# Will this change to a Trainium2 kernel pass its check?

The kernel runs 3 model parts in a row (tinystar, lstm, stablelm) on the 8 cores of one Trainium2 chip. It is written with Tile and Bass and kept as a source tree under src/, which a build step joins into one file. The check builds it, runs it in the instruction-level simulator with the race detector on, and compares the outputs with a reference. The source before the change passes.

## The change

~~~diff
--- a/src/duet.py
+++ b/src/duet.py
@@ -40,21 +40,21 @@
     def pieces(self):
         low, high = (0, 1), (2, 3)
         return (
-            (self.pump(2), self.second_drive, self.own_inputs(0), self.by_step(2), self.by_step(3), self.drive(1, low)),
-            (self.pump(2), self.own_inputs(1), self.drive(1, high), self.turn(5)),
-            (self.pump(2), self.project(0), self.first_rows, self.by_step(4), self.by_step(5), self.drive(2, low)),
-            (self.pump(2), self.own_inputs(2), self.drive(2, high), self.statistics, self.turn(5)),
-            (self.pump(2), self.by_step(6), self.by_step(7), self.drive(3, low), self.turned),
-            (self.pump(2), self.own_inputs(3), self.drive(3, high), self.qkv(0), self.turn(3)),
-            (self.pump(2), self.project(1), self.qkv(1)),
-            (self.pump(2), self.project(2), self.qkv(2), self.rotate),
+            (self.pump(2), self.second_drive, self.own_inputs(0), self.turn(3)),
+            (self.pump(2), self.by_step(2), self.by_step(3), self.own_inputs(1), self.drive(1, low), self.drive(1, high), self.turn(1)),
+            (self.pump(2), self.by_step(4), self.project(0), self.first_rows, self.turn(4)),
+            (self.pump(2), self.by_step(5), self.own_inputs(2), self.drive(2, low), self.drive(2, high), self.statistics, self.turn(1)),
+            (self.pump(2), self.turned, self.by_step(6), self.qkv(0), self.turn(1)),
+            (self.pump(2), self.by_step(7), self.own_inputs(3), self.drive(3, low), self.drive(3, high), self.turn(1)),
+            (self.pump(2), self.project(1), self.qkv(1), self.turn(1)),
+            (self.pump(2), self.project(2), self.qkv(2), self.rotate, self.turn(1)),
         )
     def sends(self):
         ls, sl, gather = self.ls, self.sl, self.exchange.gather
         inputs = lambda n: lambda: start.send_inputs(ls, self.exchange, n)
         rows = lambda i: lambda: self.outputs.rows(self.exchange, ls, i)
         tokens = lambda: self.outputs.tokens(self.exchange, ls)
-        return ((inputs(4),), (inputs(5),), (lambda: gather(sl.x[:], ls.first[:]), inputs(6)), (inputs(7),), (rows(0),), (), (rows(1),),
+        return ((inputs(2), inputs(3)), (inputs(4),), (lambda: gather(sl.x[:], ls.first[:]), inputs(5)), (inputs(6),), (inputs(7), rows(0)), (), (rows(1),),
                 (rows(2), tokens))
     def run(self, x, outputs):
         self.outputs = outputs
--- a/src/lstm/config.py
+++ b/src/lstm/config.py
@@ -5,5 +5,5 @@
 GATES = (0, 1, 3, 2)
 IN, FORGET, OUT, CELL = range(4)
 PITCH = 256
-EARLY = 4
+EARLY = 2
 
--- a/src/lstm/start.py
+++ b/src/lstm/start.py
@@ -21,9 +21,9 @@
         s.done(s.dve, p.y0, arena.pairs[3])
         s.done(s.pe, p.y0, c.ident, arena.pairs[3])
     for n in range(EARLY):
-        send_inputs(p, exchange, n, hold=n == 1)
-def send_inputs(p, exchange, n, hold=False):
-    exchange.gather(p.xt[n][:], p.xsend[:, n].rearrange("p f b -> p (f b)"), hold=hold)
+        send_inputs(p, exchange, n)
+def send_inputs(p, exchange, n):
+    exchange.gather(p.xt[n][:], p.xsend[:, n].rearrange("p f b -> p (f b)"))
 def start_state(lanes, arena, c, p):
     nc = lanes.nc
     with Section(lanes, "start_state") as s:
~~~

## Review

Nothing of duet.py is printed yet beyond the change, which moves sends and drives between pieces, lowers EARLY and drops hold. The question is how the pieces and the sends of src/duet.py are consumed, and what turn, drive, by_step, own_inputs and turned each do.

~~~text
$ cat -n src/duet.py | sed -n '1,80p'
1	from src.common import norm
2	from src.common.order import Section
3	from src.common.types import Act
4	from src.lstm import cell, project, start, steps
5	from src.stablelm import attend, heads, load, output
6	class Duet:
7	    def __init__(self, lanes, arena, c, ls, sl, keys, stream, exchange):
8	        self.lanes, self.arena, self.c, self.ls, self.sl, self.stream, self.exchange = lanes, arena, c, ls, sl, stream, exchange
9	        self.keys = keys
10	        self.own = [lanes.dma(f"own{i}") for i in range(5)]
11	    def turn(self, n):
12	        return lambda s: self.keys.turn(s, n)
13	    def pump(self, n):
14	        return lambda s: self.stream.pump(s, n)
15	    def drive(self, i, quarters, step=(0, 1)):
16	        return lambda s: cell.drive(s, self.arena, self.c, self.ls, i, quarters, step)
17	    def second_drive(self, s):
18	        s.pe.wait(s.dve, s.dve.n)
19	        self.drive(0, range(4), (1,))(s)
20	    def by_step(self, n):
21	        return lambda s: s.give(("inputs", n // 2), s.dve, cell.by_step(s, s.dve, self.ls, n // 2, n % 2))
22	    def own_inputs(self, i):
23	        def piece(s):
24	            s.sp.wait(s.dve, s.dve.n)
25	            project.own_columns(s, self.c, self.ls, i, self.own[i])
26	        return piece
27	    def project(self, i):
28	        return lambda s: project.pair(s, self.arena, self.c, self.ls, i, 7)
29	    def first_rows(self, s):
30	        project.first_rows(s, self.arena, self.c, self.ls, 6)
31	    def statistics(self, s):
32	        heads.statistics(s, self.sl)
33	        load.own_input(s, self.c, self.sl, self.own[4])
34	    def turned(self, s):
35	        heads.turned(s, self.arena, self.c, self.sl)
36	    def qkv(self, part):
37	        return lambda s: heads.project(s, self.arena, self.c, self.sl, part)
38	    def rotate(self, s):
39	        heads.rotate(s, self.sl)
40	    def pieces(self):
41	        low, high = (0, 1), (2, 3)
42	        return (
43	            (self.pump(2), self.second_drive, self.own_inputs(0), self.by_step(2), self.by_step(3), self.drive(1, low)),
44	            (self.pump(2), self.own_inputs(1), self.drive(1, high), self.turn(5)),
45	            (self.pump(2), self.project(0), self.first_rows, self.by_step(4), self.by_step(5), self.drive(2, low)),
46	            (self.pump(2), self.own_inputs(2), self.drive(2, high), self.statistics, self.turn(5)),
47	            (self.pump(2), self.by_step(6), self.by_step(7), self.drive(3, low), self.turned),
48	            (self.pump(2), self.own_inputs(3), self.drive(3, high), self.qkv(0), self.turn(3)),
49	            (self.pump(2), self.project(1), self.qkv(1)),
50	            (self.pump(2), self.project(2), self.qkv(2), self.rotate),
51	        )
52	    def sends(self):
53	        ls, sl, gather = self.ls, self.sl, self.exchange.gather
54	        inputs = lambda n: lambda: start.send_inputs(ls, self.exchange, n)
55	        rows = lambda i: lambda: self.outputs.rows(self.exchange, ls, i)
56	        tokens = lambda: self.outputs.tokens(self.exchange, ls)
57	        return ((inputs(4),), (inputs(5),), (lambda: gather(sl.x[:], ls.first[:]), inputs(6)), (inputs(7),), (rows(0),), (), (rows(1),),
58	                (rows(2), tokens))
59	    def run(self, x, outputs):
60	        self.outputs = outputs
61	        lanes, arena, c, ls, sl = self.lanes, self.arena, self.c, self.ls, self.sl
62	        start.turned(lanes, arena, c, ls, x, self.exchange)
63	        with Section(lanes, "wait") as s:
64	            self.keys.turn(s, 4)
65	        start.start_state(lanes, arena, c, ls)
66	        for n, (pieces, sends) in enumerate(zip(self.pieces(), self.sends())):
67	            steps.run(lanes, arena, c, ls, n, self.exchange, self.turn(5), pieces, sends)
68	            if n == 3:
69	                norm.power(lanes, c, sl, self.exchange.cc.last_trigger)
70	        with Section(lanes, "queries") as s:
71	            s.act.mark(lanes.nc.scalar.activation(c.spark[:], c.minus_half[:], Act.Exp))
72	            s.done(s.act, c.spark, c.minus_half)
73	            self.stream.pump(s, len(self.stream.loads) - self.stream.sent)
74	            heads.spread(s, self.arena, self.c, self.sl)
75	        self.decode()
76	        outputs.rows(self.exchange, ls, 3)
77	        outputs.store_tokens()
78	        for i in range(4):
79	            outputs.store_rows(i)
80	        for half in range(2):
~~~

The pieces and sends are run one pair per step by steps.run. The question is in what order steps.run places pieces and sends.

~~~text
$ cat -n src/lstm/steps.py | sed -n '1,25p'
1	from src.common.order import Section
2	from src.lstm import cell
3	def run(lanes, arena, c, p, n, exchange, wait, pieces, after):
4	    i, t = divmod(n, 2)
5	    with Section(lanes, f"step{n}") as s:
6	        if n == 0:
7	            state = p.h0t
8	            first, ready = cell.back(s, arena, p, 0, 0, state)
9	            wait(s)
10	            ready, _ = (cell.by_step(s, s.dve, p, 0, k) for k in range(2))
11	            s.pe.wait(s.dve, ready)
12	            cell.drive(s, arena, c, p, 0, range(4), (0,))
13	            first = ready = s.pe.n
14	            s.done(s.pe, state)
15	        else:
16	            state = p.state[(n - 1) // 2]
17	            first, ready = cell.back(s, arena, p, i, t, state[:, (n - 1) % 2])
18	            s.hand(s.pe, state)
19	        cell.advance(s, arena, p, i, t, ready)
20	        s.sp.wait(s.pe, first)
21	        for piece in pieces:
22	            piece(s)
23	    exchange.gather(p.state[i][:, t], p.send[t][:])
24	    for piece in after:
25	        piece()
~~~

The pieces are given to a Section from order.py with done and give. The question is how Section orders engines and what give records.

~~~text
$ cat -n src/common/order.py | sed -n '1,67p'
1	class Lane:
2	    def __init__(self, engine, sem):
3	        self.engine, self.sem, self.n, self.seen = engine, sem, 0, {}
4	    def mark(self, inst, by=1):
5	        inst.then_inc(self.sem, by)
6	        self.n += by
7	        return self.n
8	    def wait(self, other, n):
9	        if n > self.seen.get(other, 0):
10	            self.engine.wait_ge(other.sem, n)
11	            self.seen[other] = n
12	    def wait_self(self):
13	        self.wait(self, self.n)
14	class Lanes:
15	    def __init__(self, tc):
16	        nc = tc.nc
17	        self.tc, self.nc = tc, nc
18	        self.pe = Lane(nc.tensor, tc.alloc_semaphore("lane_pe"))
19	        self.act = Lane(nc.scalar, tc.alloc_semaphore("lane_act"))
20	        self.dve = Lane(nc.vector, tc.alloc_semaphore("lane_dve"))
21	        self.pool = Lane(nc.gpsimd, tc.alloc_semaphore("lane_pool"))
22	        self.sp = Lane(nc.sync, None)
23	        self.dmas = []
24	    def dma(self, name):
25	        lane = Lane(None, self.tc.alloc_semaphore(name))
26	        self.dmas.append(lane)
27	        return lane
28	class Section:
29	    def __init__(self, lanes, name):
30	        self.lanes, self.name, self.keys, self.credits, self.arrivals = lanes, name, {}, {}, {}
31	        self.ends, self.hands = {}, []
32	        self.pe, self.act, self.dve, self.pool, self.sp = lanes.pe, lanes.act, lanes.dve, lanes.pool, lanes.sp
33	    def _all(self):
34	        return [self.pe, self.act, self.dve, self.pool, self.sp, *self.lanes.dmas]
35	    def __enter__(self):
36	        for lane in self._all():
37	            lane.n, lane.seen = 0, {}
38	        self.guard = self.lanes.tc.tile_critical(name=self.name, done=self.keys)
39	        self.guard.__enter__()
40	        return self
41	    def done(self, lane, *tensors):
42	        self.ends.setdefault(lane, {}).update((t.name, t) for t in tensors)
43	    def hand(self, lane, *tensors, skip=0):
44	        self.hands.append((lane, lane.n + skip, tensors))
45	    def give(self, what, lane, n=None):
46	        self.credits.setdefault(what, []).append((lane, lane.n if n is None else n))
47	    def claim(self, lane, *what):
48	        for one in what:
49	            for other, n in self.credits.pop(one, ()):
50	                lane.wait(other, n)
51	    def arrived(self, lane, tensor):
52	        for dma, n in self.arrivals.get(tensor.name, ()):
53	            lane.wait(dma, n)
54	    def load(self, lane, out, in_, *tensors, engine=None, run=None):
55	        cap = {"max_dma_last_dim": run} if run else {}
56	        n = lane.mark((engine or self.lanes.nc.sync).dma_start(out=out, in_=in_, **cap), 16)
57	        if tensors:
58	            self.done(lane, *tensors)
59	        return n
60	    def __exit__(self, *args):
61	        if args[0] is None:
62	            for lane, n, tensors in self.hands:
63	                self.keys.setdefault((lane.sem, min(n, lane.n)), []).extend(t[:] for t in tensors)
64	            for lane in self._all():
65	                if lane.n:
66	                    self.keys.setdefault((lane.sem, lane.n), []).extend(t[:] for t in self.ends.get(lane, {}).values())
67	        return self.guard.__exit__(*args)
~~~

The drives and by_step of duet.py call into cell.py. The question is which banks and tiles drive and by_step read and write, and with which waits.

~~~text
$ cat -n src/lstm/cell.py | sed -n '1,60p'
1	from src.common import moves
2	from src.common.types import P, Act, Alu
3	from src.lstm.config import CELL, FORGET, FT, IN, KT, OUT, PITCH, SEQS
4	def gates_of(arena, i):
5	    return arena.bank(2 * (i % 2), 2)
6	def fold(s, p):
7	    both = p.w_in[:, 0:2, :]
8	    s.dve.mark(s.lanes.nc.vector.tensor_tensor(both, both, p.w_in[:, FT:KT, :], Alu.add))
9	    s.done(s.dve, p.w_in)
10	def by_step(s, lane, p, i, t):
11	    src = p.xt[2 * i + t]
12	    view = src[:].rearrange("p r (f b) -> p f b r", f=FT)
13	    n = moves.copy(s, lane, p.xs[i][:, t].rearrange("p f (b r) -> p f b r", r=8), view)
14	    s.done(lane, p.xs[i], src)
15	    return n
16	def drive(s, arena, c, p, i, quarters, steps=(0, 1)):
17	    nc, gates = s.lanes.nc, gates_of(arena, i)
18	    s.claim(s.pe, ("inputs", i), ("gates", i % 2))
19	    for q in quarters:
20	        out = gates[:, q * PITCH + steps[0] * SEQS:q * PITCH + (steps[-1] + 1) * SEQS]
21	        for k in range(FT):
22	            nc.tensor.matmul(out, lhsT=p.w_in[:, k, q * P:(q + 1) * P], rhs=p.xs[i][:, steps[0]:steps[-1] + 1, k, :], start=i > 0 and q % 2 == 0 and k == 0, stop=False,
23	                             skip_group_check=True)
24	        last = nc.tensor.matmul(out, lhsT=p.b_in[:, q * P:(q + 1) * P], rhs=c.ones[:, 0:len(steps) * SEQS], start=False, stop=False,
25	                                skip_group_check=True)
26	    s.pe.mark(last)
27	    s.done(s.pe, p.w_in, p.b_in, p.xs[i], c.ones, arena.pairs[i % 2])
28	def back(s, arena, p, i, t, state):
29	    nc, gates = s.lanes.nc, gates_of(arena, i)
30	    for q in (IN, FORGET, OUT, CELL):
31	        at = q * PITCH + t * SEQS
32	        for k in range(KT):
33	            last = nc.tensor.matmul(gates[:, at:at + SEQS], lhsT=p.w_back[:, k, q * P:(q + 1) * P], rhs=state[:, k, :], start=i + t == 0 and q % 2 == 0 and k == 0,
34	                                    stop=k == KT - 1, skip_group_check=True)
35	            if q == IN and k == 0:
36	                first = s.pe.mark(last)
37	    s.done(s.pe, p.w_back, arena.pairs[i % 2])
38	    return first, s.pe.mark(last)
39	def advance(s, arena, p, i, t, ready):
40	    nc, gates = s.lanes.nc, gates_of(arena, i)
41	    view = gates.rearrange("p (q n) -> p q n", n=PITCH)[:, :, t * SEQS:(t + 1) * SEQS]
42	    old, new = p.cell[t], p.cell[1 - t]
43	    s.act.wait(s.pe, ready)
44	    sig = s.act.mark(nc.scalar.activation(p.gate[:, 0:3, :], view[:, 0:3, :], Act.Sigmoid))
45	    tan = s.act.mark(nc.scalar.activation(p.gate[:, CELL, :], view[:, CELL, :], Act.Tanh))
46	    s.give(("gates", i % 2), s.act, tan)
47	    s.hand(s.act, arena.pairs[i % 2])
48	    s.dve.wait(s.act, sig)
49	    s.dve.mark(nc.vector.tensor_tensor(p.prod[:, 1, :], p.gate[:, FORGET, :], old[:], Alu.mult))
50	    s.dve.wait(s.act, tan)
51	    s.dve.mark(nc.vector.tensor_tensor(p.prod[:, 0, :], p.gate[:, IN, :], p.gate[:, CELL, :], Alu.mult))
52	    s.dve.wait_self()
53	    n = s.dve.mark(nc.vector.tensor_tensor(new[:], p.prod[:, 0, :], p.prod[:, 1, :], Alu.add))
54	    s.act.wait(s.dve, n)
55	    n = s.act.mark(nc.scalar.activation(p.prod[:, 0, :], new[:], Act.Tanh))
56	    s.dve.wait(s.act, n)
57	    s.hand(s.act, p.gate, p.prod, new)
58	    s.dve.mark(nc.vector.tensor_tensor(p.send[t][:], p.gate[:, OUT, :], p.prod[:, 0, :], Alu.mult))
59	    s.hand(s.dve, p.send[t])
60	    s.hand(s.dve, p.gate, p.prod, *p.cell, skip=1)
~~~

qkv(0) moves from step 5 to step 4. The pieces statistics, turned and qkv call into heads.py. The question is what they read and write and which waits they carry.

~~~text
$ cat -n src/stablelm/heads.py | sed -n '1,80p'
1	from src.common import moves, norm
2	from src.common.types import P, Alu, Axis
3	from src.stablelm.config import BATCH, E, EPS, GROUPS, HEADS, KT, OWN, PER, ROT
4	def halves(p):
5	    x = p.x[:].rearrange("b r n -> b (r n)")
6	    return [x[:, h * 512:(h + 1) * 512] for h in range(2)]
7	def statistics(s, p):
8	    norm.stats(s, halves(p), p, EPS)
9	    s.done(s.dve, p.x)
10	def turned(s, arena, c, p):
11	    ready = [norm.centre(s, p.xn[:, h * 512:(h + 1) * 512], x, p) for h, x in enumerate(halves(p))]
12	    s.done(s.dve, p.mv, p.rstd, p.xn, p.x)
13	    for h, lane in enumerate((s.dve, s.act)):
14	        ps = arena.bank16(6 + h)
15	        n = norm.turn(s, c, 6 + h, ps, [p.xn[:, k * P:(k + 1) * P] for k in range(4 * h, 4 * h + 4)], ready[h])
16	        lane.wait(s.pe, n)
17	        for k in (*range(4 * h, 4 * h + 4), *range(8 + 4 * h, 12 + 4 * h)):
18	            i = k % 4
19	            norm.scale(s, lane, p.ht[:, k, :], ps[:, i * P:(i + 1) * P], p.vec[:, k:k + 1], p.vec[:, KT + k:KT + k + 1])
20	        s.give(6 + h, lane)
21	        s.done(lane, p.ht, p.vec, arena.pairs[3])
22	    s.done(s.pe, p.xn, c.ident, arena.pairs[3])
23	def project(s, arena, c, p, n):
24	    nc = s.lanes.nc
25	    bank, cols = 6 + n % 2, slice(n * OWN, (n + 1) * OWN)
26	    s.claim(s.pe, bank)
27	    ps = arena.bank(bank)[:, 0:OWN]
28	    for k in range(KT):
29	        nc.tensor.matmul(ps, lhsT=p.ht[:, k, :], rhs=p.w[n][:, k, :], start=k == 0, stop=False)
30	    k = s.pe.mark(nc.tensor.matmul(ps, lhsT=c.ones[:, 0:P], rhs=p.bias[:, cols], start=False, stop=True))
31	    s.give(p.w[n].name, s.pe, k)
32	    lane = s.dve if n % 2 else s.act
33	    s.give(bank, lane, moves.copy_after(s, lane, p.qkv[:, cols], ps, (s.pe, k)))
34	    s.done(s.pe, p.ht, p.w[n], p.bias, c.ones, arena.pairs[3])
35	    s.done(lane, p.qkv, arena.pairs[3])
36	def rotate(s, p):
37	    nc = s.lanes.nc
38	    x = p.qkv[:, 0:2 * OWN].rearrange("p (h t r) -> p h t r", h=2 * HEADS, r=ROT)[:, :, 0:2, :]
39	    a, b = (p.rot[:, i, :].rearrange("p (h t r) -> p h t r", t=2, r=ROT) for i in range(2))
40	    s.dve.mark(nc.vector.tensor_tensor(a, x, p.cs[:, 0:2, :].unsqueeze(1).to_broadcast([P, 2 * HEADS, 2, ROT]), Alu.mult))
41	    for t in range(2):
42	        one = p.cs[:, 2 + t:3 + t, :].to_broadcast([P, 2 * HEADS, ROT])
43	        s.dve.mark(nc.vector.tensor_tensor(b[:, :, t, :], x[:, :, 1 - t, :], one, Alu.mult))
44	    s.dve.wait_self()
45	    n = s.dve.mark(nc.vector.tensor_tensor(x, a, b, Alu.add))
46	    s.dve.wait_self()
47	    q, k = p.qkv[:, 0:OWN], p.qkv[:, OWN:2 * OWN]
48	    s.dve.mark(nc.vector.tensor_tensor(k, q, k, Alu.mult))
49	    s.dve.wait_self()
50	    s.dve.mark(nc.vector.tensor_reduce(p.stat[:, 7, :], k.rearrange("p (h e) -> p h e", e=E), axis=Axis.X, op=Alu.add))
51	    s.act.wait(s.dve, n)
52	    for t in range(2):
53	        moves.copy(s, s.act, p.qd[:, :, t * E:(t + 1) * E], q.rearrange("p (h e) -> p h e", e=E))
54	    s.done(s.dve, p.qkv, p.rot, p.cs, p.stat)
55	    s.done(s.act, p.qkv, p.qd)
56	def regroup(s, p, ps, values, out, picks, rows=slice(0, P)):
57	    nc, n = s.lanes.nc, rows.stop - rows.start
58	    spread = p.conv[:, picks, 0:n].rearrange("p (c j) -> p c j", j=PER)
59	    cols = n // PER
60	    first = rows.start // PER
61	    wide = values[:, first:first + cols].unsqueeze(2).to_broadcast([P, cols, PER])
62	    k = s.dve.mark(nc.vector.tensor_tensor(spread, wide, p.place[:].unsqueeze(1).to_broadcast([P, cols, PER]), Alu.mult))
63	    s.pe.wait(s.dve, k)
64	    k = s.pe.mark(nc.tensor.matmul(ps[rows, 0:GROUPS], lhsT=p.conv[:, picks, 0:n], rhs=p.quarter[:], start=True, stop=True))
65	    k = moves.copy_after(s, s.dve, out[rows], ps[rows, 0:GROUPS], (s.pe, k))
66	    s.done(s.pe, p.conv, p.quarter)
67	    s.done(s.dve, p.conv, p.place, p.stat)
68	    return k
69	def spread(s, arena, c, p):
70	    nc = s.lanes.nc
71	    n = s.dve.mark(nc.vector.memset(p.qx[:], 0.0))
72	    for u, lane in enumerate((s.dve, s.act)):
73	        ps = arena.bank16(6 + u)
74	        s.claim(s.pe, 6 + u)
75	        lane.wait(s.pe, moves.turn(s, c, ps, [p.qd[:, 2 * u + i, :] for i in range(2)]))
76	        lane.wait(s.dve, n)
77	        src = ps[:, 0:2 * P].rearrange("p (h b) -> p h b", b=BATCH)
78	        out = p.qx[:].rearrange("p (h s) b -> p s h b", s=2)
79	        for t in range(2):
80	            rows = slice(t * E, (t + 1) * E)
~~~

heads.py lines 13 to 21 scale ht on dve (bank 6) and act (bank 7); project(0), line 26, claims bank 6 alone. The hazards are an ht race in step 4 and the xs halves across sections. The question is which waits norm.py adds.

~~~text
$ cat -n src/common/norm.py | sed -n '1,29p'
1	from contextlib import nullcontext
2	from src.common import moves
3	from src.common.types import Act, Alu
4	def stats(s, chunks, p, eps):
5	    for i, x in enumerate(chunks):
6	        s.dve.mark(s.lanes.nc.vector.bn_stats(p.st[:, i, :], x))
7	    finish_stats(s, p, eps)
8	def finish_stats(s, p, eps):
9	    nc = s.lanes.nc
10	    s.dve.wait_self()
11	    s.dve.mark(nc.vector.bn_aggr(p.mv[:], p.st[:]))
12	    s.dve.wait_self()
13	    s.dve.mark(nc.vector.tensor_scalar(p.rstd[:], p.mv[:, 1:2], eps, None, Alu.add))
14	    s.hand(s.dve, p.rstd)
15	    s.done(s.dve, p.st, p.mv)
16	def power(lanes, c, p, send=None):
17	    with lanes.tc.issue_after(send.ins) if send is not None else nullcontext():
18	        lanes.nc.gpsimd.tensor_tensor(p.rstd[:], p.rstd[:], c.minus_half[:], Alu.pow)
19	def centre(s, out, x, p):
20	    return s.dve.mark(s.lanes.nc.vector.tensor_scalar(out, x, p.mv[:, 0:1], p.rstd[:, 0:1], Alu.subtract, Alu.mult))
21	def turn(s, c, bank, ps, tiles, ready):
22	    s.claim(s.pe, bank)
23	    s.pe.wait(s.dve, ready)
24	    return moves.turn(s, c, ps, tiles)
25	def scale(s, lane, out, ps, gain, bias):
26	    nc = s.lanes.nc
27	    if lane is s.dve:
28	        return lane.mark(nc.vector.tensor_scalar(out, ps, gain, bias, Alu.mult, Alu.add))
29	    return lane.mark(nc.scalar.activation(out, ps, Act.Identity, bias=bias, scale=gain))
~~~

norm.py lines 21 to 24 wait on dve and the bank's credits only, so no printed line makes pe wait for act's ht writes before qkv(0). norm.turn, copy_after and turn are called by several pieces and come from moves.py in part. The question is which waits and marks moves.py itself adds.

~~~text
$ cat -n src/common/moves.py | sed -n '1,15p'
1	from src.common.types import P
2	def turn(s, c, out, tiles, rows=slice(0, P)):
3	    n, at = rows.stop - rows.start, 0
4	    for t in tiles:
5	        cols = t.shape[-1]
6	        last = s.lanes.nc.tensor.transpose(out[0:cols, at:at + n], t, c.ident[rows, rows])
7	        at += n
8	    return s.pe.mark(last)
9	def copy(s, lane, out, in_):
10	    nc = s.lanes.nc
11	    return lane.mark((nc.scalar.copy if lane is s.act else nc.vector.tensor_copy)(out, in_))
12	def copy_after(s, lane, out, in_, *counts):
13	    for other, n in counts:
14	        lane.wait(other, n)
15	    return copy(s, lane, out, in_)
~~~

heads.py printed the reads of ht over KT but not the size KT. The question is what value stablelm/config.py gives it.

~~~text
$ grep -rnE '^[A-Z_, ]+ = ' src
src/main.py:2:EIGHT = ("core_a", "core_b", "hbm")
src/tinystar/config.py:1:LAYERS = 2
src/tinystar/config.py:2:TOKENS, D, HEADS, E, FFN = 1024, 768, 12, 64, 3072
src/tinystar/config.py:3:KT = D // 128
src/tinystar/config.py:4:EPS = 1e-5
src/tinystar/config.py:5:SCALE = 0.125
src/tinystar/config.py:6:NEG = -1e30
src/tinystar/config.py:7:JT = 8
src/tinystar/config.py:8:HALF = D // 2
src/tinystar/config.py:9:GROUPS, PER = 3, 4
src/tinystar/config.py:10:ROWS = 32
src/tinystar/config.py:11:G_A, B_A, G_M, B_M, B_UP, B_Q, B_KV = 0, 6, 12, 18, 24, 48, 60
src/tinystar/config.py:12:VECTORS = 61
src/tinystar/ffn.py:7:UP_BANKS = (4, 5, 0, 1, 4, 5)
src/tinystar/attend.py:6:PASS = (3, 1, 2, 0)
src/schedule.py:17:SENDS = 2 + STEPS + STEPS + 1 + 1 + STEPS // 2 + 2 + 2
src/common/arena.py:2:KB = 1024
src/common/arena.py:3:SIZES = {F32: 4, BF16: 2, U8: 1}
src/common/arena.py:4:REGIONS = {
src/common/arena.py:11:END = 160 * KB + 47616
src/common/stream.py:1:RING = 10
src/common/types.py:4:CORES = 8
src/common/types.py:5:P = 128
src/common/types.py:6:GROUPS = [list(range(CORES))]
src/lstm/config.py:1:STEPS, SEQS, HID = 8, 96, 1024
src/lstm/config.py:2:KT = HID // 128
src/lstm/config.py:3:FT = 6
src/lstm/config.py:4:FIRST_I, PER = 32, 12
src/lstm/config.py:5:GATES = (0, 1, 3, 2)
src/lstm/config.py:6:IN, FORGET, OUT, CELL = range(4)
src/lstm/config.py:7:PITCH = 256
src/lstm/config.py:8:EARLY = 4
src/build.py:13:SRC = Path(__file__).resolve().parent
src/build.py:14:NAME = (SRC / "NAME").read_text().strip()
src/build.py:15:FUNCS = (ast.FunctionDef, ast.AsyncFunctionDef, ast.Lambda)
src/build.py:16:COMPS = (ast.ListComp, ast.SetComp, ast.DictComp, ast.GeneratorExp)
src/build.py:155:LOADED = {}
src/stablelm/config.py:1:BATCH, D, HEADS, E, PAST = 128, 2048, 4, 64, 128
src/stablelm/config.py:2:HALF = D // 2
src/stablelm/config.py:3:KT = D // 128
(50 lines in all)
~~~

The ht read in step 4 looks unordered with act. The question is where docs describe what a critical section orders inside itself.

~~~text
$ grep -rnE 'race|stale|uninitiali[sz]ed|unwritten|critical' docs
(library or docs, not printed)
~~~

Docs lines printed so far did not show what a critical section orders inside itself; SKILL.md line 168 points to 02-tile.md. The question is what that file says of engine order inside tile_critical.

~~~text
$ grep -rnE 'tile_critical|[Cc]ritical section' docs/trainium-docs/programming-models/02-tile.md
(library or docs, not printed)
~~~

The grep of 02-tile.md pointed to lines 116 to 140: inside a critical section Tile adds no waits between instructions. The question is what waits at a section's entry and per engine with done.

~~~text
$ cat -n docs/trainium-docs/programming-models/02-tile.md | sed -n '116,185p'
(library or docs, not printed)
~~~

Lines 118 to 157 of 02-tile.md show that Tile, for a section with done=, orders a body's instructions behind earlier work on their tensors, but puts no waits between the instructions of one body. ht in step4 weighs most. The question is whether the run reports a data race there.

## Verdict

1. The change respreads sends, drives and key turns, drops hold, and puts qkv(0) behind turned in one section, step4.
2. Before, turned ran in step4 and qkv(0) in step5. heads.py line 21 lists ht as done on both lanes, so Tile ordered pe behind act at the section edge.
3. Now both share a body, and between the instructions of one body Tile puts no waits (02-tile.md line 118). act writes ht 4 to 7 and 12 to 15 (heads.py lines 13 to 19) and gives bank 7 at line 20. project(0) claims bank 6 (lines 25, 26), which carries dve's count, then reads ht 0 to 15 (lines 28, 29). by_step(6) adds no pe wait. pe is unordered with act: this should fire.
4. Input halves: by_step(4) in step2 and by_step(5) in step3 feed drive(2); xs is done on dve (cell.py line 14), so the section edge orders the first half and the claim the second. This hazard is closed.

Forecast: data race.

## The check

~~~text
tile_stack_tinystar_lstm_stablelm.py: 35 modules, 1531 lines
E   concourse.bass_interp.WorkerRaceCondition: Worker process crashed during simulation: 1 (exit code 1), 2 (exit code 1), 3 (exit code 1), 4 (exit code 1), 6 (exit code 1), 7 (exit code 1), 8 (exit code 1)
E   Worker 1 raised bass_rust.RaceCondition: Single-core race (core 0)
E   READ(timed_kernel/sl_ht_228) without proper synchronization with prior op WRITE(timed_kernel/sl_ht_228) which is Activation instruction #187, but this READ is only synchronized with Activation instructions through #186.
E   Prior Instruction I-2906 : ACT Activation wait:S[lane_pe]>=242 out=[dt.bfloat16@timed_kernel/sl_ht_228_set+512:[[2048, 128], [1, 128]]] in=[dt.bfloat16@banks67_set+1024:[[2048, 128], [1, 128]], dt.float32@timed_kernel/sl_vec_180_set+20:[[32, 128], [1, 1]], dt.float32@timed_kernel/sl_vec_180_set+4:[[32, 128], [1, 1]], 0] func=ActivationFunctionType.Identity  update:S[lane_act]++1 layer=timed_kernel
E   Current Instruction I-2920 :  PE Matmult out=[dt.float32@banks67_set:[[1024, 128], [1, 256]]] in=[dt.bfloat16@timed_kernel/sl_wq_187_set+1024:[[4096, 128], [1, 256]], dt.bfloat16@timed_kernel/sl_ht_228_set+512:[[2048, 128], [1, 128]]] start_tensor_calc=False stop_tensor_calc=False tile_size=(128, 128) tile_position=(0, 0)  layer=timed_kernel
E   Prior WRITE AP: PhysicalAccessPattern(ap=[[2048, 128], [1, 128]], offset=512, dtype=dt.bfloat16, dynamic_ap_info=None, memref='timed_kernel/sl_ht_228', memsetref='timed_kernel/sl_ht_228_set', shape_register=None, bass_ap=None)
E   Current READ AP: PhysicalAccessPattern(ap=[[2048, 128], [1, 128]], offset=512, dtype=dt.bfloat16, dynamic_ap_info=None, memref='timed_kernel/sl_ht_228', memsetref='timed_kernel/sl_ht_228_set', shape_register=None, bass_ap=None)
E   Shadow view of prior WRITE:1636
E   Shadow view of current READ:1636
E   Prior Instruction Traceback:
E     File "test_sim_stack_tinystar_lstm_stablelm.py", line 1161, in test_tile_stack_tinystar_lstm_stablelm
E       _rtest()
E     File "test_sim_stack_tinystar_lstm_stablelm.py", line 867, in test_tile_stack_tinystar_lstm_stablelm
E       _ret = tile_stack_tinystar_lstm_stablelm_kernel(tc, ins, outs)
E     File "src/main.py:9, in tile_stack_tinystar_lstm_stablelm_kernel
E       schedule__run(tc, ins, outs)
E     File "src/schedule.py:51, in schedule__run
E       duet__Duet(lanes, arena, c, ls, sl, keys, stream, exchange).run(ts.x, outputs)
E     File "src/duet.py:67, in run
E       lstm_steps__run(lanes, arena, c, ls, n, self.exchange, self.turn(5), pieces, sends)
E     File "src/lstm/steps.py:22, in lstm_steps__run
E       piece(s)
E     File "src/duet.py:35, in turned
E       stablelm_heads__turned(s, self.arena, self.c, self.sl)
E     File "src/stablelm/heads.py:19, in stablelm_heads__turned
E       common_norm__scale(s, lane, p.ht[:, k, :], ps[:, i * common_types__P:(i + 1) * common_types__P], p.vec[:, k:k + 1], p.vec[:, stablelm_config__KT + k:stablelm_config__KT + k + 1])
E     File "src/common/norm.py:29, in common_norm__scale
E       return lane.mark(nc.scalar.activation(out, ps, common_types__Act.Identity, bias=bias, scale=gain))
E   Current Instruction Traceback:
E     File "test_sim_stack_tinystar_lstm_stablelm.py", line 1161, in test_tile_stack_tinystar_lstm_stablelm
E       _rtest()
E     File "test_sim_stack_tinystar_lstm_stablelm.py", line 867, in test_tile_stack_tinystar_lstm_stablelm
E       _ret = tile_stack_tinystar_lstm_stablelm_kernel(tc, ins, outs)
E     File "src/main.py:9, in tile_stack_tinystar_lstm_stablelm_kernel
E       schedule__run(tc, ins, outs)
E     File "src/schedule.py:51, in schedule__run
E       duet__Duet(lanes, arena, c, ls, sl, keys, stream, exchange).run(ts.x, outputs)
E     File "src/duet.py:67, in run
E       lstm_steps__run(lanes, arena, c, ls, n, self.exchange, self.turn(5), pieces, sends)
E     File "src/lstm/steps.py:22, in lstm_steps__run
...
E     File "src/stablelm/heads.py:29, in stablelm_heads__project
E       nc.tensor.matmul(ps, lhsT=p.ht[:, k, :], rhs=p.w[n][:, k, :], start=k == 0, stop=False)
E   caused by RuntimeError: in instruction I-2920: OpDebugInfo(OpDebugInfoData { op_name: None, tensorizer_id: None, filename: Some("tile_stack_tinystar_lstm_stablelm.py"), lineno: Some(469), bass_funcname: Some("stablelm_heads__project"), kernel_name: Some("test_tile_stack_tinystar_lstm_stablelm:timed_kernel"), 
E   (The other workers' errors are in this exception's `raised`, and on stderr.)
1 failed
~~~

## Finding the cause

The run names pe matmul I-2920 at heads.py line 29 reading sl_ht against act write I-2906 at line 19, as predicted. The question is which credit names src already uses.

~~~text
$ grep -rnE '(give|claim)\(' src
src/duet.py:21:        return lambda s: s.give(("inputs", n // 2), s.dve, cell.by_step(s, s.dve, self.ls, n // 2, n % 2))
src/tinystar/project.py:36:        s.claim(s.pe, 2 + n)
src/tinystar/project.py:47:            s.give(2 + n, lane)
src/tinystar/ffn.py:25:        s.claim(s.pe, bank)
src/common/norm.py:22:    s.claim(s.pe, bank)
src/common/warm.py:2:    s.claim(s.pe, bank)
src/common/stream.py:14:            s.give(t.name, s.pe)
src/common/stream.py:37:            s.claim(s.sp, *load.names)
src/common/order.py:45:    def give(self, what, lane, n=None):
src/common/order.py:47:    def claim(self, lane, *what):
src/lstm/project.py:11:    s.claim(s.pe, bank)
src/lstm/project.py:21:    s.give(bank, s.act, moves.copy_after(s, s.act, p.y1[i][:].rearrange("p t u -> p (t u)"), ps, (s.pe, n)))
src/lstm/project.py:28:    s.claim(s.pe, bank)
src/lstm/project.py:30:    s.give(bank, s.dve, moves.copy_after(s, s.dve, p.first[:], ps, (s.pe, n)))
src/lstm/cell.py:18:    s.claim(s.pe, ("inputs", i), ("gates", i % 2))
src/lstm/cell.py:46:    s.give(("gates", i % 2), s.act, tan)
src/stablelm/attend.py:18:            s.claim(s.pe, ("turned", keys.name))
src/stablelm/attend.py:76:        s.claim(s.pe, 4 + g)
src/stablelm/heads.py:20:        s.give(6 + h, lane)
src/stablelm/heads.py:26:    s.claim(s.pe, bank)
src/stablelm/heads.py:31:    s.give(p.w[n].name, s.pe, k)
src/stablelm/heads.py:33:    s.give(bank, lane, moves.copy_after(s, lane, p.qkv[:, cols], ps, (s.pe, k)))
src/stablelm/heads.py:74:        s.claim(s.pe, 6 + u)
src/stablelm/heads.py:82:        s.give(6 + u, lane)
src/stablelm/heads.py:84:    s.claim(s.pe, 6)
src/stablelm/heads.py:86:    s.give(6, s.dve, regroup(s, p, arena.bank(6), p.stat[:, 7, :], p.stat[:, 0, :], 0))
src/stablelm/keys.py:19:            s.claim(s.pe, 4 + q % 2)
src/stablelm/keys.py:24:            s.give(4 + q % 2, *self.copied[q])
src/stablelm/keys.py:25:            s.give(("turned", tensor.name), *self.copied[q])
~~~

It is open whether block 20 of the keys is turned before its load. The question is how the sizes of the load lists appear in src/tinystar/load.py.

~~~text
$ grep -rnE 'Load\(|slots\.(load|halves)|def (loads|cache|weights)|return|for ' src/tinystar/load.py
7:    return s.load(lane, p.xn[:], view.rearrange("i c d -> i (c d)"), p.xn)
10:    return Load(p.wkv[l], (p.wkv[l][:, :, 0:E], view("tinystar_w_k")), (p.wkv[l][:, :, E:P], view("tinystar_w_v")))
13:    for at, name in ((G_A, "g_a"), (B_A, "b_a"), (G_M, "g_m"), (B_M, "b_m")):
17:    for h, name in enumerate(("b_k", "b_v")):
21:    for h, name in enumerate(("b_o", "b_down")):
42:    loads = [p.slots.load(view("tinystar_w_q")), p.slots.halves(w_o[0], w_o[1])]
43:    return loads + [p.slots.load(up[:, :, b * D:(b + 1) * D]) for b in range(4)] + [p.slots.load(down[b]) for b in range(4)]
44:def loads(ins, p, l):
45:    return [key_value_weights(ins, p, l), *blocks(ins, p, l)]
~~~

The list sizes of stablelm and lstm loads are also needed to place keys[5] in the stream. The question is what cache and weights in src/stablelm/load.py return.

~~~text
$ cat -n src/stablelm/load.py | sed -n '1,41p'
1	import concourse.bass as bass
2	from src.common.stream import Load
3	from src.common.types import P, Alu
4	from src.stablelm.config import CHUNK, E, GROUPS, KT, OWN, PER
5	def small(s, ins, p, lane):
6	    for n, name in enumerate(("stablelm_g_a", "stablelm_b_a")):
7	        s.load(lane, p.rows[n * KT:(n + 1) * KT, :], ins[name].rearrange("(r p) -> r p", p=P))
8	    for n, name in enumerate(("stablelm_b_q", "stablelm_b_k", "stablelm_b_v")):
9	        s.load(lane, p.bias[:, n * OWN:(n + 1) * OWN], ins[name].rearrange("(o n) -> o n", o=1))
10	    for n, name in enumerate(("stablelm_cos", "stablelm_cos", "stablelm_sin", "stablelm_sin")):
11	        s.load(lane, p.cs16[:, n, :], ins[name][0:1, :].partition_broadcast(P).rearrange("p o n -> p (o n)"))
12	    s.done(lane, p.rows, p.bias, p.cs16)
13	def columns(s, arena, c, p, bank):
14	    nc, n = s.lanes.nc, 2 * KT
15	    ps = arena.bank16(bank)[:, 0:n]
16	    k = s.pe.mark(nc.tensor.transpose(ps, p.rows[:], c.ident[0:n, 0:n]))
17	    s.dve.mark(nc.vector.tensor_copy(p.cs[:], p.cs16[:]))
18	    for h in range(2):
19	        rows = slice(h * E, (h + 1) * E)
20	        s.dve.mark(nc.vector.tensor_copy(p.stack[rows, :], c.ident[rows, rows]))
21	    s.dve.mark(nc.vector.memset(p.quarter[:], 0.0))
22	    s.dve.wait_self()
23	    s.dve.mark(nc.vector.tensor_scalar(p.cs[:, 2, :], p.cs[:, 2, :], -1.0, None, Alu.mult))
24	    for g in range(GROUPS):
25	        rows = slice(g * PER, (g + 1) * PER)
26	        s.dve.mark(nc.vector.tensor_copy(p.place[rows, :], c.ident[rows, rows]))
27	        s.dve.mark(nc.vector.memset(p.quarter[rows, g:g + 1], 1.0))
28	    s.dve.wait(s.pe, k)
29	    s.dve.mark(nc.vector.tensor_copy(p.vec[:], ps))
30	    s.done(s.pe, p.rows, arena.pairs[bank // 2])
31	    s.done(s.dve, p.vec, p.cs, p.cs16, p.stack, p.place, p.quarter, c.ident, arena.pairs[bank // 2])
32	def cache(tensors, src, parts=1):
33	    n = CHUNK // parts
34	    view = lambda b: src[b:b + n].rearrange("b h (hi lo) e -> (h hi) b (lo e)", lo=4)
35	    return [Load(t, (t[:, k * n:(k + 1) * n, :], view(CHUNK * i + k * n)), run=512) for i, t in enumerate(tensors) for k in range(parts)]
36	def weights(ins, p):
37	    view = lambda name: ins["stablelm_w_" + name].rearrange("(k p) n -> p k n", p=P)
38	    return [Load(t, (t[:], view(name))) for t, name in zip((*p.w, p.w_o), "qkvo")]
39	def own_input(s, c, p, lane):
40	    src = p.x[:].rearrange("b (q r) n -> b q (r n)", r=2)[:, bass.ds(c.pid % 4, 1), :]
41	    s.load(lane, p.xown[:], src.rearrange("b q n -> b (q n)"), p.xown, p.x)
~~~

The lstm loads come before keys[5] in schedule.py lines 27 to 31. The question is how many loads src/lstm/load.py returns.

~~~text
$ cat -n src/lstm/load.py | sed -n '1,18p'
1	import concourse.bass as bass
2	from src.common.stream import Load
3	from src.common.types import P
4	from src.lstm.config import GATES, HID
5	def gate_columns(pid, w, src):
6	    view = src.rearrange("(k p) (g c u) -> p g c k u", p=P, g=4, c=8)
7	    return Load(w, *((w[:, :, q * P:(q + 1) * P], view[:, g, bass.ds(pid, 1), :, :].rearrange("p c k u -> p (c k) u")) for q, g in enumerate(GATES)))
8	def own(pid, view):
9	    return view[:, bass.ds(pid, 1)]
10	def loads(ins, c, p):
11	    bias = ins["lstm_b_in"].rearrange("(o g c u) -> o g c u", o=1, g=4, c=8)
12	    b_in = Load(p.b_in, *((p.b_in[:, q * P:(q + 1) * P], bias[:, g, bass.ds(c.pid, 1), :].rearrange("o c u -> o (c u)")) for q, g in enumerate(GATES)))
13	    c0 = own(c.pid, ins["lstm_c0"].rearrange("b (c u) -> b c u", c=8)).rearrange("b c u -> b (c u)")
14	    b_row = own(c.pid, ins["lstm_b_o"].rearrange("(o c n) -> o c n", o=1, c=8)).rearrange("o c n -> o (c n)")
15	    w_own = own(c.pid, ins["lstm_w_o"].rearrange("(k p) (c u) -> p c k u", p=P, c=8)).rearrange("p c k u -> p (c k) u")
16	    h0 = [Load(t, (t[:], ins["lstm_h0"][:, i * HID // 2:(i + 1) * HID // 2])) for i, t in enumerate(p.h0)]
17	    return [gate_columns(c.pid, p.w_back, ins["lstm_w_back"]), gate_columns(c.pid, p.w_in, ins["lstm_w_in"]), *h0, Load(p.c0, (p.c0[:], c0)),
18	            Load(p.b_row, (p.b_row[:], b_row)), b_in, Load(p.w_own, (p.w_own[:], w_own))]
~~~

Pumps before step0 include start.py line 34, ffn.py lines 52 and 66 and attend.py line 133. The question is under which loops or conditions those pumps run, so that the number sent before step0 can be added up.

~~~text
$ grep -rnE 'pump|^def |^    for |^        for |with Section|loads' src/tinystar
src/tinystar/layers.py:3:def run(lanes, arena, c, p, stream, exchange, ins, between, before_last, keys):
src/tinystar/layers.py:5:    for l in range(LAYERS):
src/tinystar/config.py:13:def upper(h):
src/tinystar/start.py:6:def gaps(nc, gap):
src/tinystar/start.py:7:    for g in range(P // ROWS):
src/tinystar/start.py:10:def rows_beyond(nc, p):
src/tinystar/start.py:14:def masks(s, arena, c, p, gap):
src/tinystar/start.py:26:def run(lanes, arena, c, p, stream, ins):
src/tinystar/start.py:32:    with Section(lanes, "start") as s:
src/tinystar/start.py:34:        stream.pump(s, 2)
src/tinystar/start.py:37:        for h in range(2):
src/tinystar/start.py:46:def later(lanes, arena, c, p, ins, gap, vectors):
src/tinystar/start.py:47:    with Section(lanes, "masks") as s:
src/tinystar/start.py:51:def second_vectors(lanes, arena, c, p):
src/tinystar/start.py:52:    with Section(lanes, "vectors") as s:
src/tinystar/project.py:5:def normed(s, arena, c, p, l, gain, bias):
src/tinystar/project.py:10:    for h, lane in enumerate((s.dve, s.act)):
src/tinystar/project.py:14:        for i in range(3):
src/tinystar/project.py:19:def chain(s, out, weights, p, tiles):
src/tinystar/project.py:20:    for k in range(KT):
src/tinystar/project.py:24:def keys_values(s, arena, p, l, tiles):
src/tinystar/project.py:32:def queries(s, arena, p, l, w, tiles):
src/tinystar/project.py:34:    for n in range(HEADS // 2):
src/tinystar/project.py:38:        for half, lane in enumerate((s.act, s.dve)):
src/tinystar/project.py:53:def run(lanes, arena, c, p, l, cached):
src/tinystar/project.py:55:    with Section(lanes, f"project{l}") as s:
src/tinystar/ffn.py:8:def residual(s, arena, c, p, l, lhs, weights, row, ready):
src/tinystar/ffn.py:10:    for h in range(2):
src/tinystar/ffn.py:12:        for k in range(n):
src/tinystar/ffn.py:22:def up(s, arena, p, l, weights, tiles):
src/tinystar/ffn.py:24:    for g, bank in enumerate(UP_BANKS):
src/tinystar/ffn.py:28:        for i in range(4):
src/tinystar/ffn.py:39:        for i in range(4):
src/tinystar/ffn.py:45:def run(lanes, arena, c, p, l, cached, stream, loads):
src/tinystar/ffn.py:47:    with Section(lanes, f"out{l}") as s:
src/tinystar/ffn.py:52:        stream.pump(s, loads[0])
src/tinystar/ffn.py:57:    with Section(lanes, f"ffn{l}") as s:
src/tinystar/ffn.py:66:        stream.pump(s, loads[1])
src/tinystar/attend.py:19:        for t, rows in ((p.kt, low), (p.vrow, high)):
src/tinystar/attend.py:36:        for b in range(0, nj, 4):
(61 lines in all)
~~~

Loads before keys[5] sum to 11+1+2+2+2+6+2+4+2+2+9=43, and pumps before step0 to 2+7+12+1+8+1+12=43, so keys[5] is pumped in step0 ahead of block 20, which closes that hazard. The question is whether the check passes once pe waits for both lanes of ht.

The message names pe matmul I-2920 (heads.py line 29), which reads sl_ht at column offset 512, block k=4, without a wait for act activation I-2906 (heads.py line 19, norm.py line 29). turned writes blocks 0 to 3 and 8 to 11 on dve, and 4 to 7 and 12 to 15 on act. Each lane gives its own bank, 6 and 7. project(0) claims bank 6, so pe waits for dve's writes and not for act's. The changed line in duet.py that lists turned, by_step(6) and qkv(0) in one step set it off: with qkv(0) in the next section, Tile ordered ht at the edge by the values listed at heads.py line 21; between the instructions of one body Tile puts no wait.

~~~diff
--- a/src/stablelm/heads.py
+++ b/src/stablelm/heads.py
@@ -18,12 +18,13 @@
             i = k % 4
             norm.scale(s, lane, p.ht[:, k, :], ps[:, i * P:(i + 1) * P], p.vec[:, k:k + 1], p.vec[:, KT + k:KT + k + 1])
         s.give(6 + h, lane)
+        s.give(p.ht.name, lane)
         s.done(lane, p.ht, p.vec, arena.pairs[3])
     s.done(s.pe, p.xn, c.ident, arena.pairs[3])
 def project(s, arena, c, p, n):
     nc = s.lanes.nc
     bank, cols = 6 + n % 2, slice(n * OWN, (n + 1) * OWN)
-    s.claim(s.pe, bank)
+    s.claim(s.pe, bank, p.ht.name)
     ps = arena.bank(bank)[:, 0:OWN]
     for k in range(KT):
         nc.tensor.matmul(ps, lhsT=p.ht[:, k, :], rhs=p.w[n][:, k, :], start=k == 0, stop=False)
~~~

The race on sl_ht should go, since pe waits for the last ht write of both dve and act before the first matmul of qkv(0). The later qkv parts find no credit for sl_ht and keep Tile's order at the section edge. The check likely passes.

~~~text
tile_stack_tinystar_lstm_stablelm.py: 35 modules, 1532 lines
Relative error of output 0 in the simulator: 4.693e-03
Relative error of output 1 in the simulator: 4.977e-03
Relative error of output 2 in the simulator: 6.113e-03
1 passed
~~~

The fix was run again with one part left out at a time (lines of the changed kernel):
- src/stablelm/heads.py:21: needed; without it: E   concourse.bass_interp.WorkerRaceCondition: Worker process crashed during simulation: 1 (exit code 1), 2 (exit code 1), 3 (exit code 1), 4 (exit code 1), 5 (exit code 1), 6 (exit code 1), 7 (exit c
- src/stablelm/heads.py:26: needed; without it: E   concourse.bass_interp.WorkerRaceCondition: Worker process crashed during simulation: 1 (exit code 1), 2 (exit code 1), 3 (exit code 1), 5 (exit code 1), 6 (exit code 1), 7 (exit code 1), 8 (exit c

## Why

In src/duet.py the change put turned and qkv(0) in one section, step4. In src/stablelm/heads.py, turned writes sl_ht on two lanes: blocks 0 to 3 and 8 to 11 on dve, 4 to 7 and 12 to 15 on act. qkv(0) claims bank 6, whose credit carries dve's count, and then pe reads all 16 blocks. The run raised a RaceCondition: pe matmul I-2920 read block 4 without synchronization with act's write I-2906. With a credit for sl_ht given by both lanes and claimed by pe, the check passed; leaving out either changed line brought back a WorkerRaceCondition.

In these runs, reading sl_ht in the section that writes it raced when pe claimed the bank alone, while a read in a later section, or behind a claim of both writers' credits, held.

Read before the verdict: src/duet.py:1-80, src/lstm/steps.py:1-25, src/common/order.py:1-67, src/lstm/cell.py:1-60, src/stablelm/heads.py:1-80, src/common/norm.py:1-29, src/common/moves.py:1-15, docs/trainium-docs/programming-models/02-tile.md:116-185.
